# Will this change to a Trainium2 kernel pass its check?

The kernel runs 3 model parts in a row (pe, gru, lumina) on the 8 cores of one Trainium2 chip. It is written with Tile and Bass and kept as a source tree under src/, which a build step joins into one file. The check builds it, runs it in the instruction-level simulator with the race detector on, and compares the outputs with a reference. The source before the change passes.

## The change

~~~diff
--- a/src/lumina/plan.py
+++ b/src/lumina/plan.py
@@ -64,7 +64,7 @@
     ("l_y", V0 + 29696, (P, 12, 32), BF, "l_down", "end"),
     ("l_yn", V0 + 30464, (32, 1536), BF, "l_down", "end"),
 )
-AFTER_TRUNK = ("l_recv", "l_h2all", "l_PT", "l_lnr", "l_rl", "l_m2", "l_send", "l_x2", "l_x2b", "l_c", "l_sq2", "l_rstd", "l_h2", "l_hid", "l_sg", "l_c2", "l_y", "l_yn", "g_yT")
+AFTER_TRUNK = ("l_h2all", "l_x2", "l_x2b", "l_c", "l_sq2", "l_rstd", "l_h2", "l_hid", "l_sg", "l_c2", "l_y", "l_yn", "g_yT")
 def trunk_use(rows):
     return [row[0] for row in rows if row[0] not in AFTER_TRUNK]
 HEADS_USE = ("k_mats", "k_minus", "pe_y0", "g_hT", "g_w_o", "g_b_o", "g_yT", "l_qa", "l_ka", "l_va", "l_m2", "l_PT", "l_lnr", "l_rl", "l_mix", "l_w_o", "l_send", "l_recv")
--- a/src/schedule.py
+++ b/src/schedule.py
@@ -44,8 +44,7 @@
         turns, v = project.run(k, folded, angles.mark, ones, lambda: marks.extend(mlp.last_rows(k, y, banks.of("rows0_last"))))
         y0_last.send(k, 0, 128, sb.pe_y0n[:, 0, 896:1024], (k.act, marks[0]))
         y0_last.send(k, 128, 32, sb.pe_y0n[0:32, 1, 896:1024], (k.act, marks[1]))
-    early = gru.Early(k, g)
-    with passage(k, "heads", plan.HEADS_USE):
+        early = gru.Early(k, g)
         lumina.weigh_heads(k, turns, v, early)
     def send_early():
         mark = early.rows()
~~~

## Review

The diff moves gru.Early and lumina.weigh_heads under an enclosing block in src/schedule.py and shortens AFTER_TRUNK in src/lumina/plan.py. This look reads src/schedule.py around the hunk: which passage encloses the moved lines now, and what follows them?

~~~text
$ cat -n src/schedule.py | sed -n '1,75p'
1	from concourse import mybir
2	from src.common import banks, tables
3	from src.common.results import Rows
4	from src.common.sections import passage
5	from src.common.warm import warm
6	from src.gru import layer as gru
7	from src.gru.output import rows as rows_of
8	from src.lumina import enter, fold, plan, project
9	from src.lumina import layer as lumina
10	from src.lumina import mlp as mlp_of_lumina
11	from src.pe import layer as pe
12	from src.pe import mlp
13	def run(k):
14	    with k.tc.manual_schedule(engines={mybir.EngineType.SP}):
15	        stages(k)
16	def stages(k):
17	    sb = k.sb
18	    y0, y0_last, y1 = Rows(k, "y0", 160, 896), Rows(k, "y0_last", 160, 128), Rows(k, "y1", 96, 768)
19	    y2 = [Rows(k, "y2a", 32, 768), Rows(k, "y2b", 32, 768)]
20	    with passage(k, "trunk", plan.trunk_use(sb.rows), (), (y0, y0_last, y1)):
21	        y, last_product, entry, angles = pe.run(k)
22	        angles.spread(k)
23	        ones, folded, y0_rows = enter.blank(k), fold.Fold(k), mlp.RowsOf(k, y, banks.of("rows0"))
24	        g, late = gru.run(k, entry, lambda: lumina.prefetch_late(k), folded, angles.make)
25	        x, free = enter.norm_and_send(k, g, late, lambda: y0_rows.turn(range(3)))
26	        folded.scale()
27	        folded.weights()
28	        last = rows_of(k, sb.l_xT[:, 0:6], (k.dve, x), banks.of("rows1_late"), sb.g_y1[:, 1], k.act)
29	        y0_rows.turn(range(3, 7))
30	        wide, narrow = y0_rows.copy(slice(0, 896))
31	        for line, mark in free:
32	            k.pe.after(line, mark)
33	        project.seed(k, folded, (0,))
34	        k.pe.after(k.act, last)
35	        mlp.output_chunk(k, y, 7, *last_product())
36	        k.pe.after(k.act, narrow)
37	        project.seed(k, folded, (1,))
38	        enter.blank_rows(k)
39	        k.x.arrived(k.pool, "nall")
40	        y0.send(k, 0, 128, sb.pe_y0n[:, 0, 0:896], (k.act, wide))
41	        y0.send(k, 128, 32, sb.pe_y0n[0:32, 1, 0:896], (k.act, narrow))
42	        y1.send(k, 64, 32, sb.g_y1[0:32, 1], (k.act, last))
43	        marks = []
44	        turns, v = project.run(k, folded, angles.mark, ones, lambda: marks.extend(mlp.last_rows(k, y, banks.of("rows0_last"))))
45	        y0_last.send(k, 0, 128, sb.pe_y0n[:, 0, 896:1024], (k.act, marks[0]))
46	        y0_last.send(k, 128, 32, sb.pe_y0n[0:32, 1, 896:1024], (k.act, marks[1]))
47	    early = gru.Early(k, g)
48	    with passage(k, "heads", plan.HEADS_USE):
49	        lumina.weigh_heads(k, turns, v, early)
50	    def send_early():
51	        mark = early.rows()
52	        warm(k, banks.of("warm_wo2"), 7)
53	        k.x.arrived(k.pool, "att1")
54	        y1.send(k, 0, 64, sb.g_y1[0:64, 0], mark)
55	    with passage(k, "middle", plan.MIDDLE_USE, (y0, y0_last, y1)):
56	        x2 = lumina.middle(k, x, send_early)
57	        for out in (y0, y0_last, y1):
58	            out.arrived(k, k.sp)
59	        k.x.arrived(k.sp, "h2b")
60	        warm(k, banks.of("warm_wo2"), 12)
61	        tables.use(k, tables.SILU)
62	    y0.store(k, k.outs[0], 10, slice(0, 896))
63	    y0_last.store(k, k.outs[0], 10, slice(896, 1024))
64	    y1.store(k, k.outs[1], 6)
65	    with passage(k, "tail", plan.TAIL_USE, y2[:1], y2[1:]):
66	        mlp_of_lumina.run(k, x2, lambda part, rows, ready: y2[part].send(k, 0, 32, rows, ready))
67	        k.x.departed(k.pool, k.x.sent)
68	        y2[0].arrived(k, k.sp)
69	    y2[0].store(k, k.outs[2], 2, slice(0, 768))
70	    with passage(k, "last", (), y2[1:]):
71	        y2[1].arrived(k, k.sp)
72	    y2[1].store(k, k.outs[2], 2, slice(768, 1536), (k.nc.sync, k.nc.scalar))
~~~

With the diff applied to these lines, the moved calls lie in the passage named trunk (line 20), whose use list is plan.trunk_use(sb.rows), and the passage named heads is gone. From the import at line 4: what does passage do with its use list at entry and exit, and what order does its boundary give between engines?

~~~text
$ cat -n src/common/sections.py | sed -n '1,60p'
1	from contextlib import contextmanager
2	@contextmanager
3	def passage(k, name, uses, rows=(), sends=()):
4	    lines = (k.pe, k.act, k.dve, k.pool) if uses else ()
5	    done = {(r.got, 1): [r.buf[:, :, :]] for r in rows}
6	    if uses:
7	        fin = k.tc.alloc_semaphore(f"fin_{name}")
8	        done[fin, len(lines)] = [*k.sb.whole(uses), *(r.buf[:, :, :] for r in sends)]
9	    with k.tc.tile_critical(name=name, done=done):
10	        yield
11	        for line in lines:
12	            line.after(line, line.n)
13	            line.e.nop().then_inc(fin, 1)
~~~

The diff drops names from AFTER_TRUNK in src/lumina/plan.py, so they join the list that trunk_use gives to the passage at src/schedule.py line 20. Where do those rows lie in memory, and who shares their bytes and until when?

~~~text
$ cat -n src/lumina/plan.py | sed -n '1,80p'
1	from src.common.names import BF, F32, P
2	from src.pe.plan import A0, W_DN
3	W0 = 68608
4	V0 = 4096
5	L0, L1 = A0, A0 + 29184 + 18048
6	ROWS = (
7	    ("l_w_qkv", W0, (P, 12, 576), BF, "down", "l_qkv"),
8	    ("l_w_o", W0 + 13824, (P, 2, 1536), BF, "down", "l_wo"),
9	    ("l_w_mod", W_DN + 32768, (P, 12, 1152), BF, "att", "wo"),
10	    ("l_w_gate", W0 + 47616, (P, 12, 512), BF, "gru", "l_ff"),
11	    ("l_w_up", W0 + 59904, (P, 12, 512), BF, "gru", "l_ff"),
12	    ("l_w_down", W0 + 72192, (P, 4, 1536), BF, "gru", "l_down"),
13	    ("l_silu", 3264, (P, 12), BF, "start", "wo"),
14	    ("l_modown", 3296, (P, 9), F32, "start", "gru"),
15	    ("l_mod", 3360, (P, 8, 9), F32, "start", "end"),
16	    ("l_g1", 3648, (P, 12), F32, "start", "end"),
17	    ("l_g2", 3712, (P, 12), F32, "start", "end"),
18	    ("l_th", 3776, (P, 12), F32, "start", "gru"),
19	    ("l_c0", 3872, (P, 12), F32, "start", "gru"),
20	    ("l_nT", L0 + 25856, (P, 6, 32), BF, "l_in", "l_in"),
21	    ("l_cx", L0 + 26240, (P, 6, 32), F32, "l_in", "l_in"),
22	    ("l_sqx", L0 + 27008, (P, 6, 32), BF, "l_in", "l_in"),
23	    ("l_rx", L0 + 27392, (P, 2, 32), F32, "l_in", "l_in"),
24	    ("l_nall", L0 + 7680, (P, 8, 6, 32), BF, "up", "l_qkv"),
25	    ("l_sh", 3936, (P, 12), BF, "start", "end"),
26	    ("l_brow", W0 + 22272, (P, 576), BF, "gru", "l_qkv"),
27	    ("l_f0", L0 + 5120, (P, 576), F32, "gru", "l_in"),
28	    ("l_f1", L0 + 10752, (P, 576), F32, "gru", "l_in"),
29	    ("l_f2", L0 + 13056, (P, 576), F32, "gru", "l_in"),
30	    ("l_f3", L0 + 15360, (P, 576), F32, "gru", "l_in"),
31	    ("l_f4", L0 + 52480, (P, 576), F32, "gru", "l_in"),
32	    ("l_f5", W0 + 19968, (P, 576), F32, "gru", "l_in"),
33	    ("l_xT", L1, (P, 12, 32), BF, "l_in", "l_wo"),
34	    ("l_angx", W0 + 84480, (P, 8, 2, 32, 2), BF, "gru", "l_in"),
35	    ("l_angn", L0 + 7424, (P, 2, 2, 32), BF, "up", "l_in"),
36	    ("l_cosT", W0 + 86784, (P, 256), BF, "gru", "l_qkv"),
37	    ("l_sinT", W0 + 87296, (P, 256), BF, "gru", "l_qkv"),
38	    ("l_recv", V0, (P, 8, 384), BF, "l_in", "l_down"),
39	    ("l_h2all", V0 + 6144, (P, 8, 12, 32), BF, "l_in", "l_ff"),
40	    ("l_sq", V0 + 18432, (P, 3, 256), BF, "l_qkv", "l_qkv"),
41	    ("l_rs", V0 + 19968, (P, 3, 256), F32, "l_qkv", "l_qkv"),
42	    ("l_ln", V0 + 23040, (P, 3, 256), F32, "l_qkv", "l_qkv"),
43	    ("l_qg", V0 + 26112, (P, 3, 256), BF, "l_qkv", "l_qkv"),
44	    ("l_t1", V0 + 27648, (P, 3, 256), BF, "l_qkv", "l_qkv"),
45	    ("l_t2", V0 + 29184, (P, 3, 256), BF, "l_qkv", "l_qkv"),
46	    ("l_qa", W_DN + 19456, (P, 3, 256), BF, "gru", "l_att"),
47	    ("l_ka", W_DN + 20992, (P, 3, 256), BF, "gru", "l_att"),
48	    ("l_va", W_DN + 22528, (P, 2, 3, 128), BF, "gru", "l_att"),
49	    ("l_PT", V0 + 35328, (P, 3, 2, 256), BF, "l_att", "l_att"),
50	    ("l_lnr", V0 + 38400, (P, 2, 256), F32, "l_att", "l_att"),
51	    ("l_rl", V0 + 40448, (P, 2, 256), F32, "l_att", "l_att"),
52	    ("l_m2", V0 + 42496, (P, 6), BF, "l_att", "l_att"),
53	    ("l_mix", V0 + 42528, (P, 2, 256), BF, "l_in", "l_wo"),
54	    ("l_send", V0 + 43552, (P, 8, 12, 32), BF, "l_wo", "l_down"),
55	    ("l_x2", V0 + 18432, (P, 12, 32), F32, "l_wo", "l_down"),
56	    ("l_x2b", V0 + 19968, (P, 12, 32), BF, "l_wo", "l_wo"),
57	    ("l_c", V0 + 20736, (P, 12, 32), F32, "l_wo", "l_wo"),
58	    ("l_sq2", V0 + 22272, (P, 12, 32), BF, "l_wo", "l_wo"),
59	    ("l_rstd", V0 + 23040, (P, 2, 32), F32, "l_wo", "l_wo"),
60	    ("l_h2", V0 + 23296, (P, 12, 32), BF, "l_wo", "l_wo"),
61	    ("l_hid", V0 + 24064, (P, 4, 256), BF, "l_ff", "l_down"),
62	    ("l_sg", V0 + 26112, (P, 2, 256), F32, "l_ff", "l_ff"),
63	    ("l_c2", V0 + 28160, (P, 12, 32), F32, "l_down", "l_down"),
64	    ("l_y", V0 + 29696, (P, 12, 32), BF, "l_down", "end"),
65	    ("l_yn", V0 + 30464, (32, 1536), BF, "l_down", "end"),
66	)
67	AFTER_TRUNK = ("l_recv", "l_h2all", "l_PT", "l_lnr", "l_rl", "l_m2", "l_send", "l_x2", "l_x2b", "l_c", "l_sq2", "l_rstd", "l_h2", "l_hid", "l_sg", "l_c2", "l_y", "l_yn", "g_yT")
68	def trunk_use(rows):
69	    return [row[0] for row in rows if row[0] not in AFTER_TRUNK]
70	HEADS_USE = ("k_mats", "k_minus", "pe_y0", "g_hT", "g_w_o", "g_b_o", "g_yT", "l_qa", "l_ka", "l_va", "l_m2", "l_PT", "l_lnr", "l_rl", "l_mix", "l_w_o", "l_send", "l_recv")
71	MIDDLE_USE = ("k_mats", "k_eps", "g_yT", "g_y1", "l_mod", "l_g2", "l_recv", "l_x2", "l_xT", "l_x2b", "l_c", "l_sq2", "l_rstd", "l_h2", "l_h2all")
72	TAIL_USE = (
73	    "k_mats", "l_mod", "l_recv", "l_x2", "l_h2all", "l_w_gate", "l_w_up", "l_w_down", "l_sg", "l_hid", "l_send", "l_c2", "l_y", "l_yn",
74	)
~~~

The passage helper gives its list to k.sb.whole and makes four engines increment one fin semaphore at exit (sections.py lines 4 to 13). In plan.py line 67, g_yT stays excluded from trunk although HEADS_USE at line 70 held it. This look asks where g_yT, HEADS_USE, tile_critical and some of the dropped tiles are named, and where Early, weigh_heads and whole are defined.

~~~text
$ grep -rnE 'g_yT|trunk_use|HEADS_USE|class Early|gru\.Early|def weigh_heads|def whole|tile_critical|l_m2|l_PT|l_send|l_recv|passage\(' src
src/gru/layer.py:35:class Early:
src/gru/layer.py:45:        self.kept = k.act.mark(k.nc.scalar.copy(k.sb.g_yT[:, :, :], self.part.banks[0]))
src/gru/layer.py:48:        return k.act, output.rows(k, k.sb.g_yT[:, :, :], (k.act, self.kept), banks.of("rows1_early"), k.sb.g_y1[:, 0], k.act)
src/gru/plan.py:24:    ("g_yT", A0 + 17664, (P, 6, 64), BF, "gru", "l_wo"),
src/schedule.py:20:    with passage(k, "trunk", plan.trunk_use(sb.rows), (), (y0, y0_last, y1)):
src/schedule.py:47:    early = gru.Early(k, g)
src/schedule.py:48:    with passage(k, "heads", plan.HEADS_USE):
src/schedule.py:55:    with passage(k, "middle", plan.MIDDLE_USE, (y0, y0_last, y1)):
src/schedule.py:65:    with passage(k, "tail", plan.TAIL_USE, y2[:1], y2[1:]):
src/schedule.py:70:    with passage(k, "last", (), y2[1:]):
src/common/arena.py:28:    def whole(self, names):
src/common/sections.py:3:def passage(k, name, uses, rows=(), sends=()):
src/common/sections.py:9:    with k.tc.tile_critical(name=name, done=done):
src/lumina/reduce.py:7:    dst, src = k.sb.l_send[:, :, m], ps.rearrange("p (s t) -> p s t", t=OWN)
src/lumina/reduce.py:17:            dst = k.sb.l_recv[:, :, :].rearrange("p r (m t) -> p r m t", t=OWN)[:, :, chunks].rearrange("p r m t -> p r (m t)")
src/lumina/reduce.py:18:            k.x.scatter(f"{key}{i}", dst, k.sb.l_send[:, :, chunks].rearrange("p s m t -> p s (m t)"), (k.pool, behind))
src/lumina/reduce.py:24:        inst = k.nc.tensor.matmul(ps, lhsT=k.sb.k_ident[:, :], rhs=k.sb.l_recv[:, r, cols], start=(r == 0), stop=(r == 7))
src/lumina/layer.py:15:def weigh_heads(k, turns, v, early):
src/lumina/plan.py:38:    ("l_recv", V0, (P, 8, 384), BF, "l_in", "l_down"),
src/lumina/plan.py:49:    ("l_PT", V0 + 35328, (P, 3, 2, 256), BF, "l_att", "l_att"),
src/lumina/plan.py:52:    ("l_m2", V0 + 42496, (P, 6), BF, "l_att", "l_att"),
src/lumina/plan.py:54:    ("l_send", V0 + 43552, (P, 8, 12, 32), BF, "l_wo", "l_down"),
src/lumina/plan.py:67:AFTER_TRUNK = ("l_recv", "l_h2all", "l_PT", "l_lnr", "l_rl", "l_m2", "l_send", "l_x2", "l_x2b", "l_c", "l_sq2", "l_rstd", "l_h2", "l_hid", "l_sg", "l_c2", "l_y", "l_yn", "g_yT")
src/lumina/plan.py:68:def trunk_use(rows):
src/lumina/plan.py:70:HEADS_USE = ("k_mats", "k_minus", "pe_y0", "g_hT", "g_w_o", "g_b_o", "g_yT", "l_qa", "l_ka", "l_va", "l_m2", "l_PT", "l_lnr", "l_rl", "l_mix", "l_w_o", "l_send", "l_recv")
src/lumina/plan.py:71:MIDDLE_USE = ("k_mats", "k_eps", "g_yT", "g_y1", "l_mod", "l_g2", "l_recv", "l_x2", "l_xT", "l_x2b", "l_c", "l_sq2", "l_rstd", "l_h2", "l_h2all")
src/lumina/plan.py:73:    "k_mats", "l_mod", "l_recv", "l_x2", "l_h2all", "l_w_gate", "l_w_up", "l_w_down", "l_sg", "l_hid", "l_send", "l_c2", "l_y", "l_yn",
src/lumina/attention.py:15:        maxima[h] = k.dve.mark(nc.vector.reduce_max(out=sb.l_m2[:, 2 * h : 2 * h + 2], in_=ps.rearrange("p (t n) -> p t n", t=TILES), axis=AXIS.X))
src/lumina/attention.py:19:        rows[h] = copier, softmax.max_rows(k, sb.l_m2[:, 2 * h : 2 * h + 2], maxima[h], TILES, ring, sb.l_qa[64:65, h], copier)
src/lumina/attention.py:26:        probs[h] = k.act.mark(nc.scalar.activation(out=sb.l_PT[:, h].rearrange("p t n -> p (t n)"), in_=ps, func=ACT.Exp, scale=SCALE))
src/lumina/attention.py:31:            done[h] = softmax.value_unit(k, sb.bank(BANKS_OUT[h])[:, 0:TOKENS], sb.l_va[:, t, h], sb.l_PT[:, h, t], probs[h], t == 0, t == TILES - 1)
~~~

The grep shows g_yT written by k.nc.scalar.copy at src/gru/layer.py line 45 and read at line 48, while trunk_use still leaves it out. Following class Early at line 35: what does its constructor queue, and what orders the copy and the later rows call?

~~~text
$ cat -n src/gru/layer.py | sed -n '1,50p'
1	from src.common import banks, tables
2	from src.common.lines import Batch
3	from src.common.warm import warm
4	from src.gru import load, output, state, steps
5	def prefetch(k, between):
6	    up = k.up_done
7	    for items, mark in ((load.input_weights(k), up[0]), (load.recurrent_weights(k), up[3]), (between, up[7]), (load.output_weights(k), up[7])):
8	        for key, out, in_ in items:
9	            k.stream.push(key, out, in_, [(k.pe, mark), (k.dve, k.x2_moved)])
10	def small_loads(k, free):
11	    batch = Batch(k.tc, "gru_small")
12	    for line, mark in free:
13	        k.pool.after(line, mark)
14	    load.small(k, batch)
15	    return batch
16	class Entry:
17	    def __init__(self, k, small):
18	        self.k, self.g, self.small, self.blank = k, steps.Steps(), small, state.blank(k)
19	    def chunk(self, c, mark):
20	        if c == 0:
21	            state.first(self.k, self.g, self.small, self.blank)
22	        self.last = mark
23	def run(k, entry, start, fold, angles):
24	    g, late = entry.g, output.Output(k, 2, 1, banks.of("late"))
25	    def seed():
26	        k.pe.after(k.act, fold.rows)
27	        warm(k, banks.of("warm_gru"), 2)
28	        late.seed()
29	    def beside(parts):
30	        return lambda: [part() for part in parts]
31	    fills = {3: (fold.scale, fold.scale), 4: (fold.scale, fold.scale), 5: (fold.scale, fold.keep_shift)}
32	    steps.run(k, g, entry.last, {0: start, 4: beside((angles, fold.shift)), 5: seed}, fills)
33	    tables.use(k, tables.ATTENTION)
34	    return g, late
35	class Early:
36	    def __init__(self, k, g):
37	        self.k, self.g, self.part = k, g, output.Output(k, 0, 2, (banks.of("early"),))
38	    def seed(self, i):
39	        self.part.seed((i,))
40	    def make(self):
41	        self.made = self.part.add(self.g, 0)
42	    def keep(self):
43	        k = self.k
44	        k.act.after(k.pe, self.made)
45	        self.kept = k.act.mark(k.nc.scalar.copy(k.sb.g_yT[:, :, :], self.part.banks[0]))
46	    def rows(self):
47	        k = self.k
48	        return k.act, output.rows(k, k.sb.g_yT[:, :, :], (k.act, self.kept), banks.of("rows1_early"), k.sb.g_y1[:, 0], k.act)
~~~

The first grep placed def whole at src/common/arena.py line 28, which sections.py line 8 calls with the use list. Does the arena allocate each row as its own tile with releases, and what does whole return for tiles that trunk now names or omits?

~~~text
$ cat -n src/common/arena.py | sed -n '1,60p'
1	from src.common.names import BF, F32, P
2	from src.common.stages import STAGES
3	FIRST, END = 16512, 229344
4	BANK = 512
5	WIDTH = {BF: 2, F32: 4}
6	def row_bytes(shape, dtype):
7	    n = WIDTH[dtype]
8	    for d in shape[1:]:
9	        n *= d
10	    return n
11	def clash(a, b):
12	    (_, at_a, shape_a, type_a, from_a, to_a), (_, at_b, shape_b, type_b, from_b, to_b) = a, b
13	    bytes_meet = at_a < at_b + row_bytes(shape_b, type_b) and at_b < at_a + row_bytes(shape_a, type_a)
14	    stage = STAGES.index
15	    return bytes_meet and stage(from_a) <= stage(to_b) and stage(from_b) <= stage(to_a)
16	class Arena:
17	    def __init__(self, nc, rows):
18	        self.rows = list(rows)
19	        for i, a in enumerate(self.rows):
20	            assert a[1] % 32 == 0 and FIRST + a[1] + row_bytes(a[2], a[3]) <= END, a
21	            for b in self.rows[:i]:
22	                assert not clash(a, b), (a, b)
23	        self._whole = {}
24	        for name, at, shape, dtype, _, _ in self.rows:
25	            self._whole[name] = nc.alloc_sbuf_tensor_at(name, list(shape), dtype, offset=FIRST + at)
26	            setattr(self, name, self._whole[name])
27	        self._psum = nc.alloc_psum_tensor("psum_banks", [P, 8 * BANK], F32)
28	    def whole(self, names):
29	        shapes = {name: shape for name, _, shape, _, _, _ in self.rows}
30	        return [*(self._whole[n][tuple(slice(None) for _ in shapes[n])] for n in names), self._psum[:, :]]
31	    def bank(self, first, count=1):
32	        return self._psum[:, first * BANK : (first + count) * BANK]
33	    def bank_bf(self, first, count=1):
34	        return self.bank(first, count).bitcast(BF)
~~~

The grep placed weigh_heads at src/lumina/layer.py line 15, the call that the diff now leaves inside trunk. What does it run?

~~~text
$ cat -n src/lumina/layer.py | sed -n '1,60p'
1	from src.lumina import attention, enter, load, output
2	def prefetch_early(k):
3	    for key, out, in_ in load.output_weights(k):
4	        k.stream.push(key, out, in_, [(k.pe, k.up_done[7])])
5	def prefetch_late(k):
6	    for key, pieces in load.mlp_weights(k):
7	        k.stream.pieces(key, pieces, [(k.pe, k.down_done)], 3)
8	class Angles:
9	    def __init__(self, k):
10	        self.batch, self.mark = enter.load_angles(k), None
11	    def spread(self, k):
12	        self.turn = enter.spread_angles(k, self.batch)
13	    def make(self):
14	        self.mark = self.turn()
15	def weigh_heads(k, turns, v, early):
16	    mixed = attention.run(k, turns, v, early.seed, early.make)
17	    early.keep()
18	    output.partials(k, mixed)
19	def middle(k, x, idle):
20	    return output.finish(k, x, idle)
~~~

The grep placed the uses of l_m2 and l_PT in src/lumina/attention.py lines 15 to 31, tiles that trunk now names. Which marks order the reads of l_qa, l_ka and l_va against their writers in project.run, and who writes l_mix?

~~~text
$ cat -n src/lumina/attention.py | sed -n '1,60p'
1	from src.common import banks, softmax
2	from src.common.names import ACT, AXIS, P
3	from src.lumina.config import HEADS, SCALE, TILES, TOKENS
4	BANKS_MAX, BANKS_ROW, BANKS_SCORE, BANKS_OUT = (banks.of(n) for n in ("l_max", "l_row", "l_score", "l_out"))
5	def run(k, turns, v, beside, idle):
6	    nc, sb = k.nc, k.sb
7	    maxima, rows, probs, done = {}, {}, {}, {}
8	    turns[2].hold(k.pe)
9	    k.pe.after(k.act, v)
10	    for h in range(HEADS):
11	        ps = sb.bank(BANKS_MAX[h])
12	        for t in range(TILES):
13	            inst = nc.tensor.matmul(ps[:, t * TOKENS : (t + 1) * TOKENS], lhsT=sb.l_qa[:, h, t * P : (t + 1) * P], rhs=sb.l_ka[:, h], start=True, stop=True)
14	        k.dve.after(k.pe, k.pe.mark(inst))
15	        maxima[h] = k.dve.mark(nc.vector.reduce_max(out=sb.l_m2[:, 2 * h : 2 * h + 2], in_=ps.rearrange("p (t n) -> p t n", t=TILES), axis=AXIS.X))
16	    ring = softmax.Pass(BANKS_ROW)
17	    for h in range(HEADS):
18	        copier = (k.act, k.act, k.dve)[h]
19	        rows[h] = copier, softmax.max_rows(k, sb.l_m2[:, 2 * h : 2 * h + 2], maxima[h], TILES, ring, sb.l_qa[64:65, h], copier)
20	    for h in range(HEADS):
21	        ps = sb.bank(BANKS_SCORE[h])
22	        k.pe.after(*rows[h])
23	        for t in range(TILES):
24	            inst = nc.tensor.matmul(ps[:, t * TOKENS : (t + 1) * TOKENS], lhsT=sb.l_ka[:, h, t * P : (t + 1) * P], rhs=sb.l_qa[:, h], start=True, stop=True)
25	        k.act.after(k.pe, k.pe.mark(inst))
26	        probs[h] = k.act.mark(nc.scalar.activation(out=sb.l_PT[:, h].rearrange("p t n -> p (t n)"), in_=ps, func=ACT.Exp, scale=SCALE))
27	    for h in range(HEADS):
28	        k.pe.after(k.dve, maxima[h])
29	        beside(h)
30	        for t in range(TILES):
31	            done[h] = softmax.value_unit(k, sb.bank(BANKS_OUT[h])[:, 0:TOKENS], sb.l_va[:, t, h], sb.l_PT[:, h, t], probs[h], t == 0, t == TILES - 1)
32	    idle()
33	    mixed = {}
34	    for group in ((0, 1), (2,)):
35	        slot = group[0] // 2
36	        for h in group:
37	            mine, sums = softmax.halves(h == 1)
38	            k.act.after(k.pe, done[h])
39	            inst = softmax.log(k, sb.l_lnr[mine, slot], sb.bank(BANKS_OUT[h])[sums, 0:TOKENS])
40	        k.act.chain(inst)
41	        rows = slice(0, 64 * len(group))
42	        k.dve.after(k.act, k.act.mark(softmax.inverse(k, sb.l_rl[rows, slot], sb.l_lnr[rows, slot])))
43	        for h in group:
44	            mine = softmax.halves(h == 1)[0]
45	            k.dve.after(k.pe, done[h])
46	            mixed[h] = k.dve.mark(nc.vector.tensor_mul(sb.l_mix[mine, h // 2], sb.bank(BANKS_OUT[h])[mine, 0:TOKENS], sb.l_rl[mine, slot]))
47	    return mixed
~~~

The attention lines 34 to 46 show that k.dve writes l_mix[mine, h // 2], with group (2,) covering 64 rows, and k.act waits for done[h]; lines 8 and 9 hold k.pe only for turns[2] and v. Output.partials takes mixed next. Which other lines in src write or read l_mix, l_qa or l_ka?

~~~text
$ grep -rnE 'l_mix|l_qa|l_ka|l_va|l_w_o\b|g_w_o|g_b_o|k_minus|def (blank|blank_rows|partials|arrived|hold|max_rows)' src
src/pe/first.py:6:def blank(k, i):
src/pe/first.py:22:    def blank(self, *parts):
src/gru/output.py:15:            lhs = sb.g_b_o[:, m * P : (m + 1) * P]
src/gru/output.py:18:            k.stream.wait(k.pe, f"g_w_o{i}")
src/gru/output.py:27:                    lhs = sb.g_w_o[:, c, at : at + P]
src/gru/state.py:31:def blank(k):
src/gru/state.py:38:    marks = turn_part(k, sb.g_nub, sb.k_minus[:, :], parity, False, True)
src/gru/plan.py:8:    ("g_w_o", W0 + 55296, (P, 6, 768), BF, "down", "l_wo"),
src/gru/plan.py:18:    ("g_b_o", G0 + 11520, (1, 768), BF, "down", "l_wo"),
src/gru/load.py:10:    return by_unit("g_w_o", k.sb.g_w_o, k.ins["gru_w_o"])
src/gru/load.py:14:    batch.load(nc.gpsimd, sb.g_b_o[:, :], ins["gru_b_o"][:].rearrange("(r n) -> r n", r=1))
src/common/stream.py:29:    def arrived(self, line, i):
src/common/results.py:13:    def arrived(self, k, line):
src/common/consts.py:6:    ("k_minus", 1024, (P, P), BF, "start", "end"),
src/common/consts.py:25:    batch.load(nc.scalar, sb.k_minus[:, :], minus[:, :])
src/common/rope.py:32:    def hold(self, line):
src/common/exchange.py:18:    def arrived(self, line, key):
src/common/softmax.py:21:def max_rows(k, m, mark, count, ring, q_row, copier):
src/common/softmax.py:27:        inst = nc.tensor.matmul(ps[:, i * P : (i + 1) * P], lhsT=m[:, i : i + 1], rhs=k.sb.k_minus[:, :], start=True, stop=True)
src/lumina/output.py:7:def partials(k, mixed):
src/lumina/output.py:11:        k.stream.wait(k.pe, f"l_w_o{i}")
src/lumina/output.py:17:        w = sb.l_w_o[:, chunk, m * P : (m + 1) * P]
src/lumina/output.py:18:        return nc.tensor.matmul(banks_of(m), lhsT=w, rhs=sb.l_mix[:, chunk], start=chunk == 0, stop=chunk == 1)
src/lumina/project.py:8:        ("lumina_gq", [(low, sb.l_qa[0:64, 0], k.act), (high, sb.l_qa[0:64, 1], k.dve)]),
src/lumina/project.py:9:        ("lumina_gk", [(low, sb.l_ka[0:64, 0], k.act), (high, sb.l_ka[0:64, 1], k.dve)]),
src/lumina/project.py:10:        ("lumina_gqk", [(low, sb.l_qa[0:64, 2], k.act), (high, sb.l_ka[0:64, 2], k.dve)]),
src/lumina/project.py:46:        inst = nc.scalar.copy(sb.l_va[:, t, head, at : at + 64], ps[:, 64 * head : 64 * head + 64])
src/lumina/plan.py:8:    ("l_w_o", W0 + 13824, (P, 2, 1536), BF, "down", "l_wo"),
src/lumina/plan.py:46:    ("l_qa", W_DN + 19456, (P, 3, 256), BF, "gru", "l_att"),
src/lumina/plan.py:47:    ("l_ka", W_DN + 20992, (P, 3, 256), BF, "gru", "l_att"),
src/lumina/plan.py:48:    ("l_va", W_DN + 22528, (P, 2, 3, 128), BF, "gru", "l_att"),
src/lumina/plan.py:53:    ("l_mix", V0 + 42528, (P, 2, 256), BF, "l_in", "l_wo"),
src/lumina/plan.py:70:HEADS_USE = ("k_mats", "k_minus", "pe_y0", "g_hT", "g_w_o", "g_b_o", "g_yT", "l_qa", "l_ka", "l_va", "l_m2", "l_PT", "l_lnr", "l_rl", "l_mix", "l_w_o", "l_send", "l_recv")
src/lumina/enter.py:44:def blank_rows(k):
src/lumina/enter.py:46:    k.pool.mark(k.nc.gpsimd.memset(k.sb.l_mix[64:128, 1], 0.0))
src/lumina/enter.py:47:def blank(k):
src/lumina/enter.py:51:    nc.gpsimd.memset(sb.l_qa[64:128, :, :], 0.0)
src/lumina/enter.py:52:    k.pool.chain(nc.gpsimd.memset(sb.l_ka[64:128, :, :], 1.0))
src/lumina/enter.py:53:    k.pool.chain(nc.gpsimd.memset(sb.l_va[:, :, :, :], 1.0))
src/lumina/enter.py:54:    return k.pool.mark(nc.gpsimd.memset(sb.l_w_o[64:128, 1], 0.0))
(46 lines in all)
~~~

In src/lumina/layer.py, weigh_heads at lines 15 to 18 calls output.partials with mixed, imported at line 1 from src.lumina. What waits does partials place on the engines before the l_mix and l_w_o reads?

~~~text
$ cat -n src/lumina/output.py | sed -n '1,60p'
1	from src.common import banks, consts, norm
2	from src.common.names import P
3	from src.common.warm import warm
4	from src.lumina import mod, reduce
5	from src.lumina.config import EPS, GATE_A, KC, OWN, PARTS, SHIFT_M, TOKENS, WIDTH
6	BANKS, BANKS_SUM, BANKS_NORM, BANK_SPARE = (banks.of(n) for n in ("part", "sum", "l_norm", "warm_wo2"))
7	def partials(k, mixed):
8	    nc, sb = k.nc, k.sb
9	    spreads, banks_of = [], lambda m: sb.bank(BANKS[m % 4])[:, 0:TOKENS]
10	    for i in range(2):
11	        k.stream.wait(k.pe, f"l_w_o{i}")
12	    def product(m, chunk):
13	        if m >= 4 and chunk == 0:
14	            k.pe.after(*spreads[m - 4])
15	        for h in ((0, 1), (2,))[chunk]:
16	            k.pe.after(k.dve, mixed[h])
17	        w = sb.l_w_o[:, chunk, m * P : (m + 1) * P]
18	        return nc.tensor.matmul(banks_of(m), lhsT=w, rhs=sb.l_mix[:, chunk], start=chunk == 0, stop=chunk == 1)
19	    for m in range(4):
20	        product(m, 0)
21	    for m in range(KC):
22	        if m >= 4:
23	            product(m, 0)
24	        mark = k.pe.mark(product(m, 1))
25	        spreads.append(reduce.spread(k, m, banks_of(m), mark))
26	        reduce.send(k, "att", spreads, "nall")
27	def finish(k, x_mark, idle):
28	    nc, sb = k.nc, k.sb
29	    idle()
30	    k.dve.after(k.dve, x_mark)
31	    for part, chunks in enumerate(PARTS):
32	        x2 = sb.l_x2[:, chunks]
33	        reduce.gated(k, "att", part, BANKS_SUM[part], GATE_A, x2)
34	        k.dve.mark(nc.vector.tensor_add(sb.l_x2b[:, chunks], x2, sb.l_xT[:, chunks]))
35	        x2_mark = k.dve.mark(nc.vector.tensor_add(x2, x2, sb.l_xT[:, chunks]))
36	    def gather(part, mark):
37	        chunks = PARTS[part]
38	        k.pool.after(k.dve, mark)
39	        k.x.gather(f"h2{'ab'[part]}", sb.l_h2all[:, :, chunks].rearrange("p r c t -> p r (c t)"), sb.l_h2[:, chunks].rearrange("p c t -> p (c t)"), (k.pool, "att1"))
40	    steps = norm.short_norm(
41	        k, x2_mark, sb.l_x2[:, :, :], sb.l_x2b[:, :, :], (k.dve, x2_mark - 1), sb.l_c[:, :, :], sb.l_sq2[:, :, :], sb.l_rstd[:, 1], sb.l_rstd[:, 0], KC, OWN, WIDTH,
42	        consts.eps(k, EPS), BANKS_NORM, sb.l_h2[:, :, :], sb.l_g2[:, :], mod.vector(k, SHIFT_M, 0, KC), PARTS, gather,
43	    )
44	    for count in (4, 8):
45	        next(steps)
46	        warm(k, BANK_SPARE, count)
47	    norm.finish(steps)
48	    return x2_mark
~~~

The grep shows a k.pool memset of l_mix[64:128, 1] at src/lumina/enter.py line 46, and output.py lines 10 to 18 make k.pe wait for mixed and two stream keys before it reads all rows of that chunk. Between them, does project.run, called at src/schedule.py line 44, make any engine wait for k.pool after that memset?

~~~text
$ cat -n src/lumina/project.py | sed -n '1,75p'
1	from src.common import banks, consts, norm, rope, vectors
2	from src.common.names import ACT, ALU, P
3	from src.lumina.config import EPS, TOKENS, XC
4	BANKS, BANKS_MEAN, BANKS_V = banks.of("pack"), banks.of("mean"), banks.of("l_v")
5	def packs(k):
6	    sb, low, high = k.sb, slice(0, 64), slice(64, 128)
7	    return (
8	        ("lumina_gq", [(low, sb.l_qa[0:64, 0], k.act), (high, sb.l_qa[0:64, 1], k.dve)]),
9	        ("lumina_gk", [(low, sb.l_ka[0:64, 0], k.act), (high, sb.l_ka[0:64, 1], k.dve)]),
10	        ("lumina_gqk", [(low, sb.l_qa[0:64, 2], k.act), (high, sb.l_ka[0:64, 2], k.dve)]),
11	    )
12	def seed(k, fold, tiles):
13	    for i in range(3) if 0 in tiles else ():
14	        fold.seed(k.sb.bank(BANKS[i])[:, 0:TOKENS], i * P, P, True)
15	    for t in tiles:
16	        fold.seed(k.sb.bank(BANKS_V[t])[:, 0:192], 384, 192, False)
17	def product(k, i, fold):
18	    nc, sb = k.nc, k.sb
19	    ps = sb.bank(BANKS[i])[:, 0:TOKENS]
20	    for c in range(XC):
21	        k.pe.after(k.dve, fold.folded[0, c])
22	        inst = nc.tensor.matmul(ps, lhsT=sb.l_w_qkv[:, c, i * P : (i + 1) * P], rhs=sb.l_nall[:, :, c], start=False, stop=(c == XC - 1), skip_group_check=True)
23	    raw = k.pe.mark(inst)
24	    k.act.after(k.pe, raw)
25	    return raw, k.act.mark(nc.scalar.activation(out=sb.l_sq[:, i], in_=ps, func=ACT.Square))
26	def head_norm(k, i, raw, square, gain):
27	    nc, sb = k.nc, k.sb
28	    ms = sb.bank(BANKS_MEAN[i % 2])[:, 0:TOKENS]
29	    k.pe.after(k.act, square)
30	    mean = k.pe.mark(nc.tensor.matmul(ms, lhsT=sb.k_head[:, :], rhs=sb.l_sq[:, i], start=True, stop=True))
31	    m = norm.root(k, BANKS_MEAN[i % 2], TOKENS, mean, 1, consts.eps(k, EPS), sb.l_ln[:, i], sb.l_rs[:, i])
32	    k.dve.after(k.pe, raw)
33	    k.dve.after(k.act, m)
34	    return k.dve.mark(nc.vector.scalar_tensor_tensor(out=sb.l_qg[:, i], in0=sb.bank(BANKS[i])[:, 0:TOKENS], scalar=vectors.col(k, gain), in1=sb.l_rs[:, i], op0=ALU.mult, op1=ALU.mult))
35	def values(k, fold, t):
36	    nc, sb = k.nc, k.sb
37	    ps = sb.bank(BANKS_V[t])[:, 0:192]
38	    for c in range(XC):
39	        k.pe.after(k.dve, fold.folded[1, c])
40	        for i in range(4):
41	            rows = ps[32 * i : 32 * i + 32]
42	            inst = nc.tensor.matmul(rows, lhsT=sb.l_nall[:, 4 * t + i, c], rhs=sb.l_w_qkv[:, c, 384:576], start=False, stop=(c == XC - 1), skip_group_check=True)
43	    k.act.after(k.pe, k.pe.mark(inst))
44	    for head in range(3):
45	        at = 64 * (head % 2)
46	        inst = nc.scalar.copy(sb.l_va[:, t, head, at : at + 64], ps[:, 64 * head : 64 * head + 64])
47	    return k.act.mark(inst)
48	def turn(k, i, mark):
49	    return rope.add(k, mark, BANKS[i], TOKENS, k.sb.l_t1[:, i], k.sb.l_t2[:, i], packs(k)[i][1])
50	def angled(k, i, normed):
51	    sb = k.sb
52	    return rope.products(k, sb.l_qg[:, i], (k.dve, normed), sb.l_cosT[:, :], sb.l_sinT[:, :], sb.l_t1[:, i], sb.l_t2[:, i], None)
53	def run(k, fold, tables, ones, beside):
54	    gains = [gain for gain, _ in packs(k)]
55	    k.dve.after(k.act, tables)
56	    k.act.after(k.pool, ones)
57	    k.x.arrived(k.pe, "nall")
58	    raws, squares, marks, turns = {}, {}, {}, {}
59	    for i in range(2):
60	        raws[i], squares[i] = product(k, i, fold)
61	    marks[0] = angled(k, 0, head_norm(k, 0, raws[0], squares[0], gains[0]))
62	    raws[2], squares[2] = product(k, 2, fold)
63	    marks[1] = angled(k, 1, head_norm(k, 1, raws[1], squares[1], gains[1]))
64	    values(k, fold, 0)
65	    marks[2] = angled(k, 2, head_norm(k, 2, raws[2], squares[2], gains[2]))
66	    turns[0] = turn(k, 0, marks[0])
67	    v = values(k, fold, 1)
68	    beside()
69	    for i in (1, 2):
70	        turns[i] = turn(k, i, marks[i])
71	    return turns, v
~~~

In project.py lines 53 to 71 one wait names k.pool, k.act.after(k.pool, ones) at line 56, and ones predates blank_rows (schedule.py lines 23, 38). Hazards: the unwaited l_mix memset, g_yT missing from trunk's list, and bank reuse after last_rows. Which lines outside project.py wait on k.pool, or mark it later, so that rope or softmax could carry the order?

~~~text
$ grep -rnE 'k\.pool([^.]|$)|k\.pool\.mark|self\.pool|blank_rows' src
src/main.py:17:        self.pool, self.sp = Line(tc, nc.gpsimd, "pool"), Line(tc, nc.sync, "sp")
src/pe/first.py:10:    k.pool.after(k.pool, k.pool.n)
src/pe/first.py:45:        self.loads.angles.done(self.k.pool)
src/pe/first.py:137:        k.pe.after(k.pool, k.cols)
src/pe/norm.py:21:    s.roots[t] = k.pool.mark(consts.inverse_root(k, rs, 1))
src/pe/norm.py:24:    k.dve.after(k.pool, s.roots[t])
src/pe/output.py:21:            k.dve.after(k.pool, k.cols)
src/pe/layer.py:35:    silu = mod.condition(k, (k.pool, k.cols))
src/pe/layer.py:42:        k.sp.after(k.pool, k.pool.mark(nc.gpsimd.memset(sb.pe_xo[:, 1], 0.0)))
src/pe/attention.py:86:    k.pe.after(k.pool, p.blank)
src/gru/state.py:28:    k.act.after(k.pool, blank)
src/gru/state.py:29:    k.dve.after(k.pool, blank)
src/schedule.py:38:        enter.blank_rows(k)
src/schedule.py:39:        k.x.arrived(k.pool, "nall")
src/schedule.py:53:        k.x.arrived(k.pool, "att1")
src/schedule.py:67:        k.x.departed(k.pool, k.x.sent)
src/common/sections.py:4:    lines = (k.pe, k.act, k.dve, k.pool) if uses else ()
src/common/rope.py:12:            spread = k.pool.mark(nc.gpsimd.tensor_copy(self.wide[:, 4 * i : 4 * i + n, h], src))
src/common/rope.py:16:        k.pe.after(k.pool, spread)
src/lumina/reduce.py:18:            k.x.scatter(f"{key}{i}", dst, k.sb.l_send[:, :, chunks].rearrange("p s m t -> p s (m t)"), (k.pool, behind))
src/lumina/output.py:39:        k.x.gather(f"h2{'ab'[part]}", sb.l_h2all[:, :, chunks].rearrange("p r c t -> p r (c t)"), sb.l_h2[:, chunks].rearrange("p c t -> p (c t)"), (k.pool, "att1"))
src/lumina/project.py:56:    k.act.after(k.pool, ones)
src/lumina/mod.py:16:    return k.pool.mark(nc.gpsimd.tensor_scalar_mul(sb.l_silu[:, :], sb.l_c0[:, :], 0.5))
src/lumina/mod.py:19:    k.pe.after(k.pool, silu)
src/lumina/enter.py:29:    k.pool.after(k.pool, k.pool.n)
src/lumina/enter.py:31:    k.pool.mark(nc.gpsimd.tensor_copy(sb.l_xT[:, XC:], sb.l_xT[:, 0:XC]))
src/lumina/enter.py:32:    k.x.gather("nall", sb.l_nall[:, :, :, :].rearrange("p r c t -> p r (c t)"), sb.l_nT[:, :, :].rearrange("p c t -> p (c t)"), (k.pool, "mod"))
src/lumina/enter.py:40:    batch.done(k.pool)
src/lumina/enter.py:44:def blank_rows(k):
src/lumina/enter.py:45:    k.pool.after(k.pool, k.pool.n)
src/lumina/enter.py:46:    k.pool.mark(k.nc.gpsimd.memset(k.sb.l_mix[64:128, 1], 0.0))
src/lumina/enter.py:50:    k.pool.after(k.pool, k.pool.n)
src/lumina/enter.py:54:    return k.pool.mark(nc.gpsimd.memset(sb.l_w_o[64:128, 1], 0.0))
~~~

No listed line answers with a k.pool wait that covers blank_rows: its memset marks at enter.py line 46, its return value is dropped, and rope.py lines 12 and 16 mark and wait for a different copy. The l_mix hazard likely fires by the lines read. The missing g_yT name and bank reuse after last_rows stay open. Does the check report the race?

## Verdict

1. The change moves gru.Early and weigh_heads into trunk and removes the heads boundary (schedule.py lines 47-49). Before, trunk ended with k.pe, k.act, k.dve and k.pool each waiting for its own count and incrementing fin (sections.py lines 10-13), declared for l_mix among others, which HEADS_USE named; heads likely began behind fin_trunk.
2. l_mix: k.pool zeroes l_mix[64:128, 1] (enter.py lines 44-46; call at schedule.py line 38), and nothing keeps its mark. k.dve writes only the lower 64 rows of that chunk for head 2 (attention.py lines 41-46). k.pe multiplies with the whole chunk (output.py line 18) after waiting for mixed and the l_w_o stream keys (lines 10-16). The k.pool wait in project.py line 56 is for ones, marked earlier (schedule.py line 23). The grep shows no later k.pool wait that carries this mark to k.pe, k.act or k.dve before chunk 1. The memset and the product are unordered. This weighs most.
3. l_recv, l_send, l_PT, l_lnr, l_rl and l_m2 join trunk's list (plan.py line 67), so the section still declares them.
4. Open: g_yT is written in trunk (gru/layer.py line 45) but not listed there; its explicit act mark covers line 48. A refusal is less likely.
5. Open: bank reuse between last_rows and attention; a failure there would likely also be a race.
6. Result: data race on l_mix.

Forecast: data race.

## The check

~~~text
tile_stack_pe_gru_lumina.py: 47 modules, 2189 lines
E   concourse.bass_interp.WorkerRaceCondition: Worker process crashed during simulation: 1 (exit code 1), 2 (exit code 1), 3 (exit code 1), 4 (exit code 1), 5 (exit code 1), 6 (exit code 1), 7 (exit code 1), 8 (exit code 1)
E   Worker 1 raised bass_rust.RaceCondition: Single-core race (core 0)
E   READ(timed_kernel/l_mix_223) without proper synchronization with prior op WRITE(timed_kernel/l_mix_223) which is Pool instruction #85, but this READ is only synchronized with Pool instructions through #83.
E   Prior Instruction I-3758 :  PL Memset wait:S[line_pool]>=57 out=[dt.bfloat16@timed_kernel/l_mix_223_set+33024:[[512, 64], [1, 256]]] mode=Const constant=0  update:S[line_pool]++1 layer=timed_kernel
E   Current Instruction I-4055 :  PE Matmult wait:S[line_dve]>=213 out=[dt.float32@psum_banks_set:[[4096, 128], [1, 256]]] in=[dt.bfloat16@timed_kernel/l_mix_223_set+256:[[512, 128], [1, 256]], dt.bfloat16@timed_kernel/l_w_o_178_set+1536:[[3072, 128], [1, 128]]] start_tensor_calc=False stop_tensor_calc=True tile_size=(128, 128) tile_position=(0, 0)  update:S[line_pe]++1 layer=timed_kernel
E   Prior WRITE AP: PhysicalAccessPattern(ap=[[512, 64], [1, 256]], offset=33024, dtype=dt.bfloat16, dynamic_ap_info=None, memref='timed_kernel/l_mix_223', memsetref='timed_kernel/l_mix_223_set', shape_register=None, bass_ap=None)
E   Current READ AP: PhysicalAccessPattern(ap=[[512, 128], [1, 256]], offset=256, dtype=dt.bfloat16, dynamic_ap_info=None, memref='timed_kernel/l_mix_223', memsetref='timed_kernel/l_mix_223_set', shape_register=None, bass_ap=None)
E   Shadow view of prior WRITE:2053
E   Shadow view of current READ:2319
E   Prior Instruction Traceback:
E     File "test_sim_stack_pe_gru_lumina.py", line 1161, in test_tile_stack_pe_gru_lumina
E       _rtest()
E     File "test_sim_stack_pe_gru_lumina.py", line 867, in test_tile_stack_pe_gru_lumina
E       _ret = tile_stack_pe_gru_lumina_kernel(tc, ins, outs)
E     File "src/main.py:36, in tile_stack_pe_gru_lumina_kernel
E       schedule__run(k)
E     File "src/schedule.py:15, in schedule__run
E       schedule__stages(k)
E     File "src/schedule.py:38, in schedule__stages
E       lumina_enter__blank_rows(k)
E     File "src/lumina/enter.py:46, in lumina_enter__blank_rows
E       k.pool.mark(k.nc.gpsimd.memset(k.sb.l_mix[64:128, 1], 0.0))
E   Current Instruction Traceback:
E     File "test_sim_stack_pe_gru_lumina.py", line 1161, in test_tile_stack_pe_gru_lumina
E       _rtest()
E     File "test_sim_stack_pe_gru_lumina.py", line 867, in test_tile_stack_pe_gru_lumina
E       _ret = tile_stack_pe_gru_lumina_kernel(tc, ins, outs)
E     File "src/main.py:36, in tile_stack_pe_gru_lumina_kernel
E       schedule__run(k)
E     File "src/schedule.py:15, in schedule__run
E       schedule__stages(k)
E     File "src/schedule.py:48, in schedule__stages
E       lumina_layer__weigh_heads(k, turns, v, early)
E     File "src/lumina/layer.py:18, in lumina_layer__weigh_heads
E       lumina_output__partials(k, mixed)
E     File "src/lumina/output.py:24, in lumina_output__partials
E       mark = k.pe.mark(product(m, 1))
E     File "src/lumina/output.py:18, in product
E       return nc.tensor.matmul(banks_of(m), lhsT=w, rhs=sb.l_mix[:, chunk], start=chunk == 0, stop=chunk == 1)
E   caused by RuntimeError: in instruction I-4055: OpDebugInfo(OpDebugInfoData { op_name: None, tensorizer_id: None, filename: Some("tile_stack_pe_gru_lumina.py"), lineno: Some(1265), bass_funcname: Some("lumina_output__partials.<locals>.product"), kernel_name: Some("test_tile_stack_pe_gru_lumina:timed_kernel"), 
E   (The other workers' errors are in this exception's `raised`, and on stderr.)
1 failed
~~~

## Finding the cause

The check reports the l_mix race: the Pool memset of src/lumina/enter.py line 46 against the matmul of src/lumina/output.py line 18, synchronized with Pool only through #83. Before a wait is placed, its form matters. Following Line in src/common/lines.py, the module from which src/gru/layer.py line 2 imports Batch: does after emit its own wait instruction, skip covered counts and accept a late mark?

~~~text
$ cat -n src/common/lines.py | sed -n '1,70p'
1	class Line:
2	    def __init__(self, tc, engine, name):
3	        self.e, self.name = engine, name
4	        self.sem = tc.alloc_semaphore(f"line_{name}")
5	        self.n = 0
6	        self.seen = {}
7	    def mark(self, inst):
8	        inst.then_inc(self.sem, 1)
9	        self.n += 1
10	        return self.n
11	    def chain(self, inst):
12	        value = self.mark(inst)
13	        self.after(self, value)
14	        return value
15	    def after(self, line, value):
16	        if value and self.seen.get(line.name, 0) < value:
17	            self.e.wait_ge(line.sem, value)
18	            self.seen[line.name] = value
19	class Batch:
20	    def __init__(self, tc, name):
21	        self.name, self.sem, self.n = name, tc.alloc_semaphore(f"batch_{name}"), 0
22	    def load(self, engine, out, in_):
23	        engine.dma_start(out=out, in_=in_).then_inc(self.sem, 16)
24	        self.n += 16
25	        return self
26	    def done(self, line):
27	        if line.seen.get(self.name, 0) < self.n:
28	            line.e.wait_ge(self.sem, self.n)
29	            line.seen[self.name] = self.n
~~~

The report places the memset at src/lumina/enter.py line 46, and the earlier grep shows a wait of k.pool on its own count at line 45. This look reads the neighbourhood in that file: what does k.pool queue before and after blank_rows, and does the function return its mark?

~~~text
$ cat -n src/lumina/enter.py | sed -n '20,56p'
20	    centred = k.dve.mark(nc.vector.scalar_tensor_tensor(out=sb.l_cx[:, :, :], in0=mean, scalar=-1.0 / GRU_WIDTH, in1=sb.l_xT[:, 0:XC], op0=ALU.mult, op1=ALU.add))
21	    k.act.after(k.dve, centred)
22	    squared = k.act.mark(nc.scalar.activation(out=sb.l_sqx[:, :, :], in_=sb.l_cx[:, :, :], func=ACT.Square))
23	    total = norm.sums(k, [(sb.l_sqx[:, c], k.act, squared) for c in range(XC)], BANKS_NORM[1], n)
24	    root = norm.root(k, BANKS_NORM[1], n, total, GRU_WIDTH, consts.eps(k, EPS), sb.l_rx[:, 1], sb.l_rx[:, 0])
25	    k.dve.after(k.act, root)
26	    k.dve.after(k.dve, centred)
27	    normed = k.dve.mark(nc.vector.tensor_mul(sb.l_nT[:, :, :], sb.l_cx[:, :, :], row(sb.l_rx[:, 0])))
28	    k.pool.after(k.dve, normed)
29	    k.pool.after(k.pool, k.pool.n)
30	    k.pool.after(k.dve, x)
31	    k.pool.mark(nc.gpsimd.tensor_copy(sb.l_xT[:, XC:], sb.l_xT[:, 0:XC]))
32	    k.x.gather("nall", sb.l_nall[:, :, :, :].rearrange("p r c t -> p r (c t)"), sb.l_nT[:, :, :].rearrange("p c t -> p (c t)"), (k.pool, "mod"))
33	    return x, ((k.act, root), (k.dve, normed))
34	def load_angles(k):
35	    batch = Batch(k.tc, "l_angles")
36	    load.angles(k, batch)
37	    return batch
38	def spread_angles(k, batch):
39	    sb = k.sb
40	    batch.done(k.pool)
41	    k.pool.after(k.pe, k.down_done)
42	    angles = rope.Tables(sb.l_angx, BANK_ANGLES)
43	    return angles.spread(k, [(sb.l_angn[:, i], out[:, :].rearrange("p (c s b) -> p s c b", s=2, b=16)) for i, out in enumerate((sb.l_cosT, sb.l_sinT))])
44	def blank_rows(k):
45	    k.pool.after(k.pool, k.pool.n)
46	    k.pool.mark(k.nc.gpsimd.memset(k.sb.l_mix[64:128, 1], 0.0))
47	def blank(k):
48	    nc, sb = k.nc, k.sb
49	    k.pool.after(k.pe, k.down_done)
50	    k.pool.after(k.pool, k.pool.n)
51	    nc.gpsimd.memset(sb.l_qa[64:128, :, :], 0.0)
52	    k.pool.chain(nc.gpsimd.memset(sb.l_ka[64:128, :, :], 1.0))
53	    k.pool.chain(nc.gpsimd.memset(sb.l_va[:, :, :, :], 1.0))
54	    return k.pool.mark(nc.gpsimd.memset(sb.l_w_o[64:128, 1], 0.0))
~~~

The race report leaves open whether bank reuse after last_rows also lost its order with the heads boundary gone. The names rows0_last, l_max, l_row, l_score, l_out, early and part were printed in schedule.py, attention.py, gru/layer.py and output.py. Which PSUM banks do these names map to, in the common banks module?

~~~text
$ grep -rnE . src/common/banks.py
1:from src.common.stages import STAGES
2:ROWS = (
3:    ("tile", (0, 1), "start", "qkv", ()),
4:    ("q", (2,), "start", "qkv", ()),
5:    ("k", (3,), "start", "qkv", ()),
6:    ("pair", (4, 5), "start", "qkv", ()),
7:    ("v", (6,), "start", "qkv", ()),
8:    ("spare", (7,), "start", "qkv", ()),
9:    ("max", (0, 1, 2), "att", "att", ()),
10:    ("max_first", (1, 2, 3, 4), "att", "att", ("max",)),
11:    ("score", (3, 4, 5), "att", "att", ("max_first",)),
12:    ("out", (6, 7), "att", "att", ()),
13:    ("own", (1, 2), "att", "att", ("max", "max_first")),
14:    ("mod", (0,), "att", "att", ("max",)),
15:    ("wo", (0, 1, 2, 3), "wo", "wo", ()),
16:    ("norm_b", (0, 1), "wo", "wo", ("wo",)),
17:    ("wo_b", (6,), "wo", "wo", ()),
18:    ("norm", (4, 5), "wo", "wo", ()),
19:    ("warm_wo", (3,), "wo", "wo", ("wo",)),
20:    ("up", (0, 1, 2, 3, 6, 7, 4, 5), "up", "up", ()),
21:    ("down", (0, 1, 2, 3), "down", "down", ()),
22:    ("rows0", (4, 7), "gru_out", "gru_out", ()),
23:    ("gate_rx", (0, 1), "gru", "gru", ()),
24:    ("gate_z", (2, 3), "gru", "gru", ()),
25:    ("gate_h", (4,), "gru", "gru", ()),
26:    ("state", (5, 6), "down", "gru", ()),
27:    ("warm_gru", (7,), "gru", "gru", ()),
28:    ("shift", (7, 3), "gru", "gru", ("gate_z", "warm_gru")),
29:    ("angles", (1,), "gru", "gru", ("gate_rx",)),
30:    ("late", (1, 3), "gru", "gru_out", ("gate_rx", "gate_z", "shift", "angles")),
31:    ("norm_x", (0, 2), "gru_out", "l_in", ()),
32:    ("rows1_late", (5,), "gru_out", "l_in", ()),
33:    ("down_last", (5,), "l_in", "l_in", ("rows1_late",)),
34:    ("warm_in", (3,), "l_in", "l_in", ()),
35:    ("pack", (0, 1, 2), "l_qkv", "l_qkv", ()),
36:    ("mean", (3, 4), "l_qkv", "l_qkv", ()),
37:    ("rows0_last", (5,), "l_qkv", "l_qkv", ()),
38:    ("l_v", (6, 7), "l_qkv", "l_qkv", ()),
39:    ("l_score", (0, 1, 2), "l_att", "l_att", ()),
40:    ("l_max", (3, 4, 5), "l_att", "l_att", ()),
(67 lines in all)
~~~

The bank question also needs both sides of the waits at the former boundary. The grep placed hold at src/common/rope.py line 32, which src/lumina/attention.py line 8 calls with turns[2] only. Which banks and marks does a turn cover, and does it make k.pe wait for the writers of l_qa and l_ka?

~~~text
$ cat -n src/common/rope.py | sed -n '1,75p'
1	from src.common.names import P
2	class Tables:
3	    def __init__(self, wide, bank):
4	        self.wide, self.bank, self.turned, self.copied = wide, bank, 0, 0
5	    def spread(self, k, jobs, parts=range(4)):
6	        nc, copies = k.nc, [(i, h) for i in range(len(jobs)) for h in range(2)]
7	        k.pool.after(k.pe, self.turned)
8	        for i, h in (copies[part] for part in parts):
9	            angles = jobs[i][0]
10	            n = angles.shape[1]
11	            src = angles.unsqueeze(3).broadcast_to([P, n, 32, 2])
12	            spread = k.pool.mark(nc.gpsimd.tensor_copy(self.wide[:, 4 * i : 4 * i + n, h], src))
13	        return lambda: self.turn(k, jobs, spread)
14	    def turn(self, k, jobs, spread):
15	        nc, sb = k.nc, k.sb
16	        k.pe.after(k.pool, spread)
17	        k.pe.after(k.act, self.copied)
18	        ps = sb.bank_bf(self.bank)
19	        for i, (angles, _) in enumerate(jobs):
20	            for t in range(angles.shape[1]):
21	                src = self.wide[:, 4 * i + t].rearrange("p h i two -> p (h i two)")
22	                inst = nc.tensor.transpose(ps[:, (4 * i + t) * P : (4 * i + t + 1) * P], src, sb.k_ident[:, :])
23	        self.turned = k.pe.mark(inst)
24	        k.act.after(k.pe, self.turned)
25	        for i, (angles, out) in enumerate(jobs):
26	            cols = ps[:, 4 * i * P : (4 * i + angles.shape[1]) * P]
27	            self.copied = k.act.mark(nc.scalar.copy(out, cols.rearrange("p (t c b) -> p t c b", c=8, b=16)))
28	        return self.copied
29	class Turn:
30	    def __init__(self, raw, turned, read):
31	        self.raw, self.turned, self.read = raw, turned, read
32	    def hold(self, line):
33	        for pair in self.read:
34	            line.after(*pair)
35	def products(k, raw, raw_mark, cos, sin, t1, t2, free):
36	    k.dve.after(*raw_mark)
37	    k.dve.after(k.pe, free)
38	    k.nc.vector.tensor_mul(t1, raw, cos)
39	    return k.dve.mark(k.nc.vector.tensor_mul(t2, raw, sin))
40	def add(k, mark, bank, n, t1, t2, outs):
41	    nc, sb = k.nc, k.sb
42	    ps = sb.bank(bank)[:, 0:n]
43	    k.pe.after(k.dve, mark)
44	    nc.tensor.matmul(ps, lhsT=sb.k_ident[:, :], rhs=t1, start=True, stop=False)
45	    turned = k.pe.mark(nc.tensor.matmul(ps, lhsT=sb.k_turn[:, :], rhs=t2, start=False, stop=True))
46	    read = []
47	    for rows, dst, line in outs:
48	        line.after(k.pe, turned)
49	        read.append((line, line.mark((nc.scalar.copy if line is k.act else nc.vector.tensor_copy)(dst, ps[rows]))))
50	    return Turn(mark, turned, read)
~~~

Line.after emits wait_ge for a value that is set and that seen does not cover, and blank_rows returns nothing (lines.py lines 15 to 18, enter.py lines 44 to 46). Rope.add returns act and dve marks that hold waits for; l_max shares bank 5 with rows0_last. The bank list stopped at line 40: where do l_row, l_out, early and part lie?

~~~text
$ cat -n src/common/banks.py | sed -n '39,67p'
39	    ("l_score", (0, 1, 2), "l_att", "l_att", ()),
40	    ("l_max", (3, 4, 5), "l_att", "l_att", ()),
41	    ("l_out", (3, 4, 5), "l_att", "l_att", ("l_max",)),
42	    ("l_row", (6, 7), "l_att", "l_att", ()),
43	    ("warm_att", (7,), "l_att", "l_att", ("l_row",)),
44	    ("early", (7,), "l_att", "l_att", ("l_row", "warm_att")),
45	    ("part", (0, 1, 2, 6), "l_wo", "l_wo", ()),
46	    ("sum", (7, 0), "l_wo", "l_wo", ("part",)),
47	    ("rows1_early", (2,), "l_wo", "l_wo", ("part",)),
48	    ("l_norm", (3, 4), "l_wo", "l_wo", ()),
49	    ("warm_wo2", (5,), "l_wo", "l_wo", ()),
50	    ("gate", (0, 2), "l_ff", "l_ff", ()),
51	    ("gated", (1, 6), "l_ff", "l_ff", ()),
52	    ("part2", (3, 4, 5, 7), "l_down", "l_down", ()),
53	    ("sum2", (0, 6), "l_down", "l_down", ()),
54	    ("rows2", (1, 2), "l_down", "l_down", ()),
55	)
56	def checked(rows):
57	    stage, table = STAGES.index, {}
58	    for i, (name, banks, first, last, _) in enumerate(rows):
59	        for other, others, a, b, _ in rows[:i]:
60	            meet = stage(first) <= stage(b) and stage(a) <= stage(last) and set(banks) & set(others)
61	            assert not meet or other in rows[i][4], (other, name)
62	        table[name] = banks
63	    return table
64	TABLE = checked(ROWS)
65	def of(name):
66	    banks = TABLE[name]
67	    return banks[0] if len(banks) == 1 else banks
~~~

Bank and tile order inside attention also rests on the softmax helpers that src/lumina/attention.py calls at lines 19, 31, 39 and 42, and the grep placed max_rows at src/common/softmax.py line 21. Which engines do they use, and does any of them make k.pe wait for k.pool?

~~~text
$ cat -n src/common/softmax.py | sed -n '1,60p'
1	from src.common.names import ACT, AXIS, P
2	class Pass:
3	    def __init__(self, banks):
4	        self.banks, self.count, self.written, self.read = banks, 0, {}, {}
5	    def take(self, k):
6	        u = self.count
7	        self.count += 1
8	        if u >= len(self.banks):
9	            k.pe.after(*self.read[u - len(self.banks)])
10	        return u, self.banks[u % len(self.banks)]
11	def max_unit(k, ring, q, keys, k0, n, out):
12	    nc = k.nc
13	    u, bank = ring.take(k)
14	    ps = k.sb.bank(bank, -(-n // 512))
15	    for at in range(0, n, 512):
16	        m = min(512, n - at)
17	        inst = nc.tensor.matmul(ps[:, at : at + m], lhsT=q, rhs=keys[:, k0 + at : k0 + at + m], start=True, stop=True)
18	    ring.written[u] = k.pe.mark(inst)
19	    k.dve.after(k.pe, ring.written[u])
20	    ring.read[u] = (k.dve, k.dve.mark(nc.vector.reduce_max(out=out, in_=ps[:, 0:n], axis=AXIS.X)))
21	def max_rows(k, m, mark, count, ring, q_row, copier):
22	    nc = k.nc
23	    u, bank = ring.take(k)
24	    ps = k.sb.bank(bank)[64:65, 0 : count * P]
25	    k.pe.after(k.dve, mark)
26	    for i in range(count):
27	        inst = nc.tensor.matmul(ps[:, i * P : (i + 1) * P], lhsT=m[:, i : i + 1], rhs=k.sb.k_minus[:, :], start=True, stop=True)
28	    ring.written[u] = k.pe.mark(inst)
29	    copier.after(k.pe, ring.written[u])
30	    copy = nc.scalar.copy if copier is k.act else nc.vector.tensor_copy
31	    ring.read[u] = (copier, copier.mark(copy(q_row, ps)))
32	    return ring.read[u][1]
33	def score_unit(k, ring, q, keys, n, scale, probs, probs_free):
34	    nc = k.nc
35	    u, bank = ring.take(k)
36	    ps = k.sb.bank(bank)[:, 0 : len(keys) * n].rearrange("p (t n) -> p t n", n=n)
37	    for t, tile in enumerate(keys):
38	        inst = nc.tensor.matmul(ps[:, t], lhsT=tile, rhs=q, start=True, stop=True)
39	    ring.written[u] = k.pe.mark(inst)
40	    k.act.after(k.pe, ring.written[u])
41	    k.act.after(*probs_free)
42	    ring.read[u] = (k.act, k.act.mark(nc.scalar.activation(out=probs, in_=ps, func=ACT.Exp, scale=scale)))
43	    return ring.read[u][1]
44	def value_unit(k, out, values, probs, probs_mark, first, last):
45	    k.pe.after(k.act, probs_mark)
46	    return k.pe.mark(k.nc.tensor.matmul(out, lhsT=values, rhs=probs, start=first, stop=last))
47	def halves(odd):
48	    return (slice(64, 128), slice(0, 64)) if odd else (slice(0, 64), slice(64, 128))
49	def log(k, out, sums):
50	    return k.nc.scalar.activation(out=out, in_=sums, func=ACT.Ln)
51	def inverse(k, out, logs):
52	    return k.nc.scalar.activation(out=out, in_=logs, func=ACT.Exp, scale=-1.0)
~~~

The PSUM bank that early seeds is filled by output.Output in src/gru/output.py, where the grep shows a stream wait for g_w_o at line 18 and a use of g_b_o at line 15. The heads boundary stood before these matmuls too: what does seed or add wait for before it touches its bank and g_hT?

~~~text
$ cat -n src/gru/output.py | sed -n '1,60p'
1	from src.common.names import P
2	from src.gru.config import FIRST_BLOCK, KC, SEQ
3	PAIR = 2 * SEQ
4	class Output:
5	    def __init__(self, k, first, pairs, banks):
6	        self.k, self.first, self.pairs, self.n, self.each = k, first, pairs, PAIR * pairs, KC // len(banks)
7	        self.banks = [k.sb.bank(bank)[:, 0 : self.each * self.n].rearrange("p (m t) -> p m t", t=self.n) for bank in banks]
8	    def seed(self, parts=(0, 1)):
9	        k, sb, x0 = self.k, self.k.sb, SEQ * FIRST_BLOCK + PAIR * self.first
10	        chunk = [self.banks[m // self.each][:, m % self.each] for m in range(KC)]
11	        for m in range(KC) if 0 in parts else ():
12	            rhs = sb.pe_y0[:, m, x0 : x0 + self.n]
13	            k.nc.tensor.matmul(chunk[m], lhsT=sb.k_ident[:, :], rhs=rhs, start=m % self.each == 0, stop=False, skip_group_check=True)
14	        for m in range(KC) if 1 in parts else ():
15	            lhs = sb.g_b_o[:, m * P : (m + 1) * P]
16	            k.nc.tensor.matmul(chunk[m], lhsT=lhs, rhs=sb.k_ones[0:1, 0 : self.n], start=False, stop=False, skip_group_check=True)
17	        for i in range(8):
18	            k.stream.wait(k.pe, f"g_w_o{i}")
19	    def add(self, g, i):
20	        k, sb = self.k, self.k.sb
21	        last = 2 * (self.first + self.pairs)
22	        for chunks, line, marks in ((range(4), k.act, g.heads), (range(4, KC), k.dve, g.tails)):
23	            k.pe.after(line, marks[last])
24	            for m in range(self.each):
25	                at = (self.each * i + m) * P
26	                for c in chunks:
27	                    lhs = sb.g_w_o[:, c, at : at + P]
28	                    inst = self.product(i, m, lhs, c)
29	        return k.pe.mark(inst)
30	    def product(self, i, m, lhs, c):
31	        at = 64 * self.first + 48
32	        rhs = self.k.sb.g_hT[:, c].rearrange("p s b -> p (s b)")[:, at : at + 64 * self.pairs - 32]
33	        if self.pairs == 2:
34	            rhs = self.k.sb.g_hT[:, c, 1:5].rearrange("p (i s) b -> p i (s b)", i=2)[:, :, 16:48]
35	        return self.k.nc.tensor.matmul(self.banks[i][:, m], lhsT=lhs, rhs=rhs, start=False, stop=c == KC - 1, skip_group_check=True)
36	def rows(k, x, mark, bank, out, line):
37	    n = x.shape[2]
38	    ps = k.sb.bank_bf(bank)[0:n, 0 : KC * P]
39	    k.pe.after(*mark)
40	    for m in range(KC):
41	        inst = k.nc.tensor.transpose(ps[:, m * P : (m + 1) * P], x[:, m], k.sb.k_ident[:, :])
42	    line.after(k.pe, k.pe.mark(inst))
43	    return line.mark((k.nc.scalar.copy if line is k.act else k.nc.vector.tensor_copy)(out[0:n], ps))
~~~

Softmax.py and gru/output.py hold no k.pool wait; the banks list puts l_row at 6 and 7, early at 7 and part at 0, 1, 2 and 6, and the wait for v (attention.py line 9), take, the copier marks (attention.py line 22) and the waits for probs (softmax.py line 45) order those reuses. The patch keeps the merged passage and adds one wait, of k.pe for the count of the l_mix memset. Does the check accept that single wait?

The message names a READ of l_mix by a PE Matmult (src/lumina/output.py line 18, chunk 1) against the Pool memset of l_mix[64:128, 1] (src/lumina/enter.py line 46), Pool instruction #85, while the read is synchronized with Pool only through #83. The memset increments line_pool, but blank_rows drops the mark, and the matmul waits on line_dve for mixed[2], whose DVE writer fills the lower 64 rows only. The change joined the passages trunk and heads, so the boundary between the memset and the matmul disappeared: in src/common/sections.py lines 11 to 13 each of k.pe, k.act, k.dve and k.pool waited for its own count and incremented fin_trunk. No other wait read carries the memset's count to k.pe before chunk 1.

~~~diff
--- a/src/lumina/enter.py
+++ b/src/lumina/enter.py
@@ -43,7 +43,7 @@
     return angles.spread(k, [(sb.l_angn[:, i], out[:, :].rearrange("p (c s b) -> p s c b", s=2, b=16)) for i, out in enumerate((sb.l_cosT, sb.l_sinT))])
 def blank_rows(k):
     k.pool.after(k.pool, k.pool.n)
-    k.pool.mark(k.nc.gpsimd.memset(k.sb.l_mix[64:128, 1], 0.0))
+    return k.pool.mark(k.nc.gpsimd.memset(k.sb.l_mix[64:128, 1], 0.0))
 def blank(k):
     nc, sb = k.nc, k.sb
     k.pool.after(k.pe, k.down_done)
--- a/src/schedule.py
+++ b/src/schedule.py
@@ -35,7 +35,7 @@
         mlp.output_chunk(k, y, 7, *last_product())
         k.pe.after(k.act, narrow)
         project.seed(k, folded, (1,))
-        enter.blank_rows(k)
+        blanked = enter.blank_rows(k)
         k.x.arrived(k.pool, "nall")
         y0.send(k, 0, 128, sb.pe_y0n[:, 0, 0:896], (k.act, wide))
         y0.send(k, 128, 32, sb.pe_y0n[0:32, 1, 0:896], (k.act, narrow))
@@ -45,6 +45,7 @@
         y0_last.send(k, 0, 128, sb.pe_y0n[:, 0, 896:1024], (k.act, marks[0]))
         y0_last.send(k, 128, 32, sb.pe_y0n[0:32, 1, 896:1024], (k.act, marks[1]))
         early = gru.Early(k, g)
+        k.pe.after(k.pool, blanked)
         lumina.weigh_heads(k, turns, v, early)
     def send_early():
         mark = early.rows()
~~~

The race on l_mix should be gone, because k.pe now waits for the memset's own count on line_pool before attention and partials. The check will likely pass: the bank reuses that were read carry their own marks. Some risk remains from g_yT, which trunk still does not list.

~~~text
tile_stack_pe_gru_lumina.py: 47 modules, 2190 lines
Relative error of output 0 in the simulator: 2.944e-03
Relative error of output 1 in the simulator: 4.073e-03
Relative error of output 2 in the simulator: 4.556e-03
1 passed
~~~

The fix was run again with one part left out at a time (lines of the changed kernel):
- src/lumina/enter.py:46: needed; without it: E   concourse.bass_interp.WorkerRaceCondition: Worker process crashed during simulation: 1 (exit code 1), 2 (exit code 1), 3 (exit code 1), 4 (exit code 1), 5 (exit code 1), 6 (exit code 1), 7 (exit c
- src/schedule.py:38: needed; without it: E   NameError: name 'blanked' is not defined
- src/schedule.py:48: needed; without it: E   concourse.bass_interp.WorkerRaceCondition: Worker process crashed during simulation: 1 (exit code 1), 2 (exit code 1), 3 (exit code 1), 4 (exit code 1), 5 (exit code 1), 6 (exit code 1), 7 (exit c

## Why

In src/lumina/enter.py line 46, k.pool clears l_mix[64:128, 1], and blank_rows returned no mark. In src/lumina/output.py line 18, k.pe reads all rows of that chunk after waiting for mixed[2], whose writer on k.dve fills the other 64 rows. Merging heads into trunk removed the passage boundary between these accesses. The changed kernel raised RaceCondition on l_mix: the matmul was synchronized with Pool only through #83, while the memset was #85. Returning the mark and adding k.pe.after(k.pool, blanked) passed; leaving out that wait, or the return, brought back WorkerRaceCondition, in messages cut off before any tile name. No run separates the merge from the shortened AFTER_TRUNK.

In these runs, the read of l_mix held with a passage boundary or a k.pe wait on the memset's mark between memset and read, and failed with neither, despite the wait for mixed[2].

Read before the verdict: src/schedule.py:1-75, src/common/sections.py:1-60, src/lumina/plan.py:1-80, src/gru/layer.py:1-50, src/common/arena.py:1-60, src/lumina/layer.py:1-60, src/lumina/attention.py:1-60, src/lumina/output.py:1-60, src/lumina/project.py:1-75.
